# Will this change to a Trainium2 kernel pass its check?

The kernel runs 3 model parts in a row (gptneo, difft, gpt2xl) on the 8 cores of one Trainium2 chip. It is written with Tile and Bass and kept as a source tree under src/, which a build step joins into one file. The check builds it, runs it in the instruction-level simulator with the race detector on, and compares the outputs with a reference. The source before the change passes.

## The change

~~~diff
--- a/src/order.py
+++ b/src/order.py
@@ -3,22 +3,20 @@
 d.load
 gA.stat gA.norm
 gA.qkv*2 gA.attn*1 gB.stat*1 gA.qkv*1 gA.attn*1 gA.qkv*1 gB.stat*2 gA.qkv*2 gA.attn*1 gB.stat
-+g_wo +g_wup rank
++g_wo +g_wup +g_wdown rank
 vec.turn gA.attn*1 gB.norm*5 gA.attn*1 gB.norm*5 gA.attn gB.norm
 g.own d.const
 gA.wo
 """
 REST = """
-gB.qkv*2 gB.attn*1 gB.qkv*1 gA.mid*2
-+g_wdown
-gB.attn*1 gB.qkv*1 gA.mid gB.qkv
+gB.qkv*2 gB.attn*1 gB.qkv*1 gA.mid*2 gB.attn*1 gB.qkv*1 gA.mid gB.qkv
 gB.attn*2 gA.up*2
 +x_k0
-gB.attn*1 gA.up*2 gB.attn*1 gA.up*2 gB.attn*1 gA.up*2 gB.attn
+gB.attn*1 gA.up*2 gB.attn*1 gA.up*2
++x_k1
+gB.attn*1 gA.up*2 gB.attn
 gB.wo
-gA.up*6 x.cache*4 gB.mid*1 gA.up gB.mid*1
-+x_k1
-gA.down*1 gB.mid gA.down x.cache*3
+gA.up*6 x.cache*4 gB.mid*1 gA.up gB.mid*1 gA.down*1 gB.mid gA.down x.cache*3
 gB.up*4 gA.fin*2
 +d_wqkv +d_wo
 gB.up*2 gA.fin gB.up*6 dA.qkv*1 gB.up*2 dA.qkv x.cache gB.up
@@ -32,13 +30,14 @@
 +x_wqkv +x_wo +x_v1
 dB.qkv*1 dA.fin dB.attn*1 dB.qkv dA.rows dB.attn*1 dC.qkv*1 dB.attn*1 dC.qkv gB.rows
 x.bias
-dC.attn*1 dB.attn*1 gC.rows x.qkv*1 dC.attn*1 dB.attn dC.attn*1
-dB.wo x.qkv dC.attn
+dC.attn*1 dB.attn*1 gC.rows dC.attn*1 dB.attn
+dB.wo
+dC.attn*1 x.qkv*1 dC.attn x.qkv
 dC.wo
-dB.mid*1 x.attn*2 dB.mid x.attn*3 dC.mid*1 x.attn*1
+dB.mid*1 x.attn*1 dB.mid x.attn*4 dC.mid*1 x.attn*1
 dC.mid x.attn
 +x_wup
-dB.up*1 x.wo dB.up
+dB.up*2 x.wo dB.up
 +x_wdown
 dC.up
 dB.down*3 x.up*1 dB.down x.up
@@ -48,6 +47,6 @@
 x.fin
 """
 TEXTS = (START, REST)
-GATED = {"g_wdown", "x_k0", "x_k1", "d_wqkv", "d_wo", "x_v0", "d_wgu", "d_wdown", "x_wqkv", "x_wo", "x_v1", "x_wup", "x_wdown"}
-FAST = GATED | {"g_wo", "g_wup"}
+GATED = {"x_k0", "x_k1", "d_wqkv", "d_wo", "x_v0", "d_wgu", "d_wdown", "x_wqkv", "x_wo", "x_v1", "x_wup", "x_wdown"}
+FAST = GATED | {"g_wo", "g_wup", "g_wdown"}
 
~~~

## Review

The diff moves the prefetches g_wdown and x_k1 earlier, drops g_wdown from GATED, and reorders x.qkv, x.attn and dB.up in src/order.py. Which files make up src/, so that the code that reads GATED, FAST and the order text can be found?

~~~text
$ wc -l src/*
    1 src/NAME
  206 src/build.py
   86 src/common/arena.py
    1 src/common/bass_.py
   60 src/common/colnorm.py
   23 src/common/consts.py
   27 src/common/ctx.py
   17 src/common/exchange.py
   23 src/common/order.py
   36 src/common/partial.py
    9 src/common/pipeline.py
   16 src/common/root.py
   44 src/common/rownorm.py
   20 src/common/rows.py
   17 src/common/rsqrt.py
   10 src/common/softmax.py
   28 src/common/spread.py
   79 src/common/stream.py
   14 src/common/total.py
   27 src/common/vectors.py
   35 src/common/world.py
   48 src/difft/attention.py
    8 src/difft/config.py
   31 src/difft/enter.py
   15 src/difft/finish.py
   23 src/difft/mlp.py
   54 src/difft/plan.py
   17 src/difft/proj.py
   45 src/difft/qkv.py
   77 src/gpt2xl/attention.py
   32 src/gpt2xl/cache.py
    8 src/gpt2xl/config.py
   42 src/gpt2xl/enter.py
   64 src/gpt2xl/mlp.py
   18 src/gpt2xl/norm.py
   59 src/gpt2xl/plan.py
   33 src/gptneo/attention.py
   11 src/gptneo/config.py
   16 src/gptneo/finish.py
   24 src/gptneo/mlp.py
   52 src/gptneo/norm.py
   51 src/gptneo/plan.py
   17 src/gptneo/proj.py
   17 src/gptneo/qkv.py
    8 src/main.py
   52 src/order.py
   45 src/schedule.py
  116 src/stages.py
 1762 total
~~~

The listing shows the order in src/order.py, its consumers likely in src/schedule.py, src/stages.py and src/common/stream.py. What does the full order text before the change say, so that the moves can be placed between their neighbours?

~~~text
$ cat -n src/order.py | sed -n '1,52p'
1	START = """
2	+g_x01 +g_gb +g_wq +g_wk +g_wv +g_x234 +g_xown
3	d.load
4	gA.stat gA.norm
5	gA.qkv*2 gA.attn*1 gB.stat*1 gA.qkv*1 gA.attn*1 gA.qkv*1 gB.stat*2 gA.qkv*2 gA.attn*1 gB.stat
6	+g_wo +g_wup rank
7	vec.turn gA.attn*1 gB.norm*5 gA.attn*1 gB.norm*5 gA.attn gB.norm
8	g.own d.const
9	gA.wo
10	"""
11	REST = """
12	gB.qkv*2 gB.attn*1 gB.qkv*1 gA.mid*2
13	+g_wdown
14	gB.attn*1 gB.qkv*1 gA.mid gB.qkv
15	gB.attn*2 gA.up*2
16	+x_k0
17	gB.attn*1 gA.up*2 gB.attn*1 gA.up*2 gB.attn*1 gA.up*2 gB.attn
18	gB.wo
19	gA.up*6 x.cache*4 gB.mid*1 gA.up gB.mid*1
20	+x_k1
21	gA.down*1 gB.mid gA.down x.cache*3
22	gB.up*4 gA.fin*2
23	+d_wqkv +d_wo
24	gB.up*2 gA.fin gB.up*6 dA.qkv*1 gB.up*2 dA.qkv x.cache gB.up
25	+x_v0
26	+d_wgu +d_wdown
27	dA.attn*1 gB.down*1 gA.rows*1 dA.attn*1 gB.down*1 gA.rows dA.attn*1 gB.down*1 dA.attn gB.down*1 dA.wo gB.down
28	gC.down*2 dA.mid*1
29	gC.down*1 dA.mid gC.down
30	gB.fin*2 gB.fin dA.up*2 gC.fin*2 dA.up gC.fin dA.down
31	dB.qkv*1
32	+x_wqkv +x_wo +x_v1
33	dB.qkv*1 dA.fin dB.attn*1 dB.qkv dA.rows dB.attn*1 dC.qkv*1 dB.attn*1 dC.qkv gB.rows
34	x.bias
35	dC.attn*1 dB.attn*1 gC.rows x.qkv*1 dC.attn*1 dB.attn dC.attn*1
36	dB.wo x.qkv dC.attn
37	dC.wo
38	dB.mid*1 x.attn*2 dB.mid x.attn*3 dC.mid*1 x.attn*1
39	dC.mid x.attn
40	+x_wup
41	dB.up*1 x.wo dB.up
42	+x_wdown
43	dC.up
44	dB.down*3 x.up*1 dB.down x.up
45	dC.down
46	x.down
47	dB.fin dC.fin dC.rows dB.rows
48	x.fin
49	"""
50	TEXTS = (START, REST)
51	GATED = {"g_wdown", "x_k0", "x_k1", "d_wqkv", "d_wo", "x_v0", "d_wgu", "d_wdown", "x_wqkv", "x_wo", "x_v1", "x_wup", "x_wdown"}
52	FAST = GATED | {"g_wo", "g_wup"}
~~~

The listing shows src/common/stream.py with 79 lines, likely the weight prefetch code. Which queue, tile, and wait does a plus-marked prefetch use, and what does gating mean there?

~~~text
$ cat -n src/common/stream.py | sed -n '1,79p'
1	from concourse import mybir
2	RING = 16
3	DEPTH = 8
4	ROW = 1024
5	class Weight:
6	    def __init__(self, tiles, each):
7	        self.tiles, self.each = tiles, each
8	    def __call__(self, kt):
9	        return self.tiles[kt // self.each][:, kt % self.each, :]
10	def rows(name, shape, dtype, dies, pieces=1):
11	    p, kt, c = shape
12	    each = -(-kt // pieces)
13	    return {f"{name}.{i}": ([p, min(each, kt - i * each), c], dtype, f"+{name}", dies) for i in range(pieces)}
14	class Ring:
15	    def __init__(self, tc):
16	        self.tc, self.turn, self.slot = tc, 0, 0
17	        self.fast = [tc.alloc_semaphore(f"fast{i}") for i in range(RING)]
18	        self.paced = [tc.alloc_semaphore(f"paced{i}") for i in range(DEPTH)]
19	    def send(self, tiles, transfers, fast=False, after=None):
20	        sems, first = self.paced, self.slot
21	        if fast:
22	            sems, first = [self.fast[self.turn % RING]], 0
23	            self.turn += 1
24	        else:
25	            self.slot += len(transfers)
26	        done = {}
27	        with self.tc.tile_critical(done=done) as section:
28	            count = dict.fromkeys(range(len(sems)), 0)
29	            for i, (engine, out, src) in enumerate(transfers):
30	                s = (first + i) % len(sems)
31	                if count[s] and not fast:
32	                    engine.wait_ge(sems[s], count[s])
33	                engine.dma_start(out=out, in_=src).then_inc(sems[s], 16)
34	                count[s] += 16
35	            done |= {(sems[s], n): tiles for s, n in count.items() if n}
36	        if after is not None:
37	            wait = mybir.DependencyInfo(mybir.DependencyClass.Sync, mybir.DependencyReason.DATA)
38	            self.tc.add_manual_dep(section, after.ins.name, wait, reason="the exchanges before it have the DMA engines to themselves")
39	class Stream:
40	    def __init__(self, k):
41	        self.k, self.lists, self.ring, self.weights = k, {}, Ring(k.tc), {}
42	    def add(self, name, *sources, turned=False):
43	        self.lists[name] = sources, turned
44	    def issue(self, name, fast=False, after=None):
45	        nc, a = self.k.nc, self.k.arena
46	        tiles, at, each = [], 0, None
47	        sources, turned = self.lists.pop(name)
48	        while f"{name}.{len(tiles)}" in a.table:
49	            piece = f"{name}.{len(tiles)}"
50	            tile, (p, kt, _) = a.new(piece), a.table[piece][0]
51	            each = each or kt
52	            transfers, col = [], 0
53	            for src in sources:
54	                wide = src.shape[1]
55	                if turned:
56	                    transfers.append((nc.sync, tile[:, :, col : col + wide], src.rearrange("(p k) c -> p k c", p=p)[:, at : at + kt, :]))
57	                else:
58	                    transfers += [(nc.sync, *t) for t in cut(tile, src, p, kt, at, col)]
59	                col += wide
60	            self.ring.send([tile], transfers, turned or fast, after)
61	            tiles.append(tile)
62	            at += kt
63	        self.weights[name] = Weight(tiles, each)
64	def cut(tile, src, p, kt, at, col):
65	    wide, left = src.shape[1], src.shape[0] - at * p
66	    most = ROW // 2
67	    step = max(1, most // wide)
68	    full = min(kt, left // p)
69	    for i in range(0, full, step):
70	        n = min(step, full - i)
71	        rows = src[(at + i) * p : (at + i + n) * p, :].rearrange("(k p) c -> p k c", p=p)
72	        for c in range(0, wide, most):
73	            end = min(c + most, wide)
74	            yield tile[:, i : i + n, col + c : col + end], rows[:, :, c:end]
75	    if full < kt:
76	        rest = left - full * p
77	        for c in range(0, wide, most):
78	            end = min(c + most, wide)
79	            yield tile[:rest, full, col + c : col + end], src[(at + full) * p :, c:end]
~~~

src/common/stream.py shows nc.sync as the queue, a rotation of 16 fast semaphores that counts sends, and a manual wait on an instruction passed as after. It takes each tile from the arena, and the listing shows src/common/arena.py. How does that file place tiles by their birth and last places, and when may two tiles share bytes?

~~~text
$ cat -n src/common/arena.py | sed -n '1,80p'
1	import bisect
2	import math
3	import random
4	from concourse import mybir
5	from src.common.world import F32
6	ALIGN = 32
7	BANK = 2048
8	CAPACITY = 212_800
9	def size_of(shape, dtype, bufs):
10	    per = math.prod(shape[1:]) * mybir.dt.size(dtype)
11	    return (per + ALIGN - 1) // ALIGN * ALIGN * bufs
12	def place(rows, names):
13	    placed, out = [], {}
14	    for name in names:
15	        size, born, dies = rows[name]
16	        at = 0
17	        for off, end, b, d in placed:
18	            if b <= dies and born <= d:
19	                if off - at >= size:
20	                    break
21	                at = max(at, end)
22	        bisect.insort(placed, (at, at + size, born, dies))
23	        out[name] = at
24	    return out, max((p[1] for p in placed), default=0)
25	def pack(rows, limit=0, seeds=8, tries=1500):
26	    best = None
27	    for seed in range(1, seeds + 1):
28	        rng = random.Random(seed)
29	        names = sorted(rows, key=lambda n: ((rows[n][1] - rows[n][2]) * rng.uniform(0.7, 1.3), n))
30	        now = place(rows, names)
31	        for i in range(tries):
32	            best = now if best is None or now[1] < best[1] else best
33	            if best[1] <= limit:
34	                return best
35	            name = rng.choice([n for n in names if now[0][n] + rows[n][0] >= now[1] - BANK])
36	            at = names.index(name)
37	            trial = names[:at] + names[at + 1 :]
38	            trial.insert(rng.randrange(at + 1), name)
39	            then = place(rows, trial)
40	            if then[1] <= now[1] + 3000 * (1 - i / tries) * rng.random():
41	                names, now = trial, then
42	    return best
43	def spans(order):
44	    first, last = {"start": -1, "end": len(order)}, {"start": -1, "end": len(order)}
45	    for i, (stage, _) in enumerate(order):
46	        first.setdefault(stage, i)
47	        last[stage] = i
48	    return first, last
49	def rows_of(order, tables):
50	    first, last = spans(order)
51	    table, rows = {}, {}
52	    for part in tables:
53	        for name, (shape, dtype, born, dies, *rest) in part.items():
54	            assert name not in table, name
55	            bufs = rest[0] if rest else 1
56	            table[name] = (shape, dtype, bufs)
57	            end = max(last[d] for d in (dies if isinstance(dies, tuple) else (dies,)))
58	            rows[name] = (size_of(shape, dtype, bufs), first[born], end)
59	            assert first[born] <= end, name
60	    return table, rows
61	class Arena:
62	    def __init__(self, tc, order, tables, banks):
63	        self.tc, self.banks, self.last = tc, banks, {}
64	        self.table, rows = rows_of(order, tables)
65	        self.offsets, self.high = pack(rows, CAPACITY)
66	        assert self.high <= CAPACITY, f"arena: {self.high} bytes of {CAPACITY}"
67	    def open(self, stack):
68	        self.sb = stack.enter_context(self.tc.tile_pool(name="arena", bufs=1))
69	        self.ps = stack.enter_context(self.tc.psum_pool(name="banks", bufs=1))
70	    def new(self, name):
71	        shape, dtype, bufs = self.table[name]
72	        tile = self.sb.tile(list(shape), dtype, name=name, tag=name, bufs=bufs, offset=self.offsets[name])
73	        self.last[name] = tile
74	        return tile
75	    def get(self, name):
76	        return self.last[name] if name in self.last else self.new(name)
77	    def bank(self, group, shape, dtype):
78	        first, count, each = self.banks[group]
79	        flat = self.ps.tile([128, each * BANK // 4], F32, name=f"ps_{group}", tag=group, bufs=count, offset=first * BANK)
80	        if dtype != F32:
~~~

src/common/arena.py lines 62 to 66 refuse more than 212800 bytes. The listing shows src/gptneo/plan.py. Which birth and death places do the g_wdown, g_wup and neighbouring tiles have?

~~~text
$ cat -n src/gptneo/plan.py | sed -n '1,51p'
1	from src.common import partial, spread, stream as st
2	from src.common.world import BF16, F32, cut
3	from src.gptneo.config import CHUNKS, DH, HEADS, HIDDEN, KT, MT, NORM_PIECES, PARTS, PIECES, WIDTH
4	P = "gptneo_"
5	SPEC = {P + n: cut(2, 1) for n in ("w_q", "w_k", "w_v", "w_up")} | {P + n: cut(2, 0) for n in ("w_o", "w_down")} | {P + "b_up": cut(1, 0)}
6	VECTORS = ("b_o", "g_m", "b_m", "b_down", "b_up")
7	COLS = HEADS * DH
8	TILES = {
9	    "g_mean": ([128, 128], F32, "start", "gB.mid"),
10	    "g_xown": ([80, WIDTH], BF16, "+g_xown", "g.own"),
11	    "g_gb": ([128, 2, KT], BF16, "+g_gb", "+g_gb"),
12	    "g_gbf": ([128, 2, KT], F32, "+g_gb", "gB.norm"),
13	    "g_hT": ([128, KT, 640], BF16, "gA.norm", "gB.qkv"),
14	    "g_qT": ([128, HEADS, 640], BF16, "gA.qkv", "gB.attn"),
15	    "g_kT": ([128, HEADS, 640], BF16, "gA.qkv", "gB.attn"),
16	    "g_v": ([128, 5, COLS], BF16, "gA.qkv", "gB.attn"),
17	    "g_p": ([128, 384], BF16, "gA.attn", "gB.attn", 3),
18	    "g_pT": ([128, 384], BF16, "gA.attn", "gB.attn", 3),
19	    "g_stat": ([128, 3], F32, "gA.attn", "gB.attn", 4),
20	}
21	for n in ("g_wq", "g_wk", "g_wv"):
22	    TILES |= st.rows(n, [128, KT, COLS], BF16, "gB.qkv", 2)
23	TILES |= st.rows("g_wo", [128, HEADS, WIDTH], BF16, "gB.wo")
24	TILES |= st.rows("g_wup", [128, KT, HIDDEN], BF16, "gB.up", 4)
25	TILES |= st.rows("g_wdown", [128, MT, WIDTH], BF16, ("gB.down", "gC.down"), 4)
26	for j in range(5):
27	    s = "AB"[j >= 2]
28	    TILES[f"g_x{j}"] = ([128, WIDTH], BF16, "+g_x01" if j < 2 else "+g_x234", f"g{s}.stat")
29	    TILES[f"g_xn{j}"] = ([128, WIDTH], BF16, f"g{s}.stat", f"g{s}.norm")
30	for s, c in CHUNKS.items():
31	    n = c.name
32	    TILES |= {
33	        f"{n}_res": ([128, c.own, KT], F32, "g.own", "gA.fin" if s == "A" else ("gB.fin", "gC.fin")),
34	        f"{n}_mixT": ([128, HEADS, 8, c.blocks, 16], BF16, f"{n}.attn", f"{n}.wo"),
35	        f"{n}_x1": ([128, c.own, KT], F32, f"{n}.mid", f"{n}.mid"),
36	        f"{n}_hid": ([128, MT, 8, c.own], BF16, f"{n}.up", "gA.down" if s == "A" else ("gB.down", "gC.down")),
37	    }
38	    TILES |= partial.rows(f"{n}1", c, KT, PIECES, f"{n}.wo", f"{n}.mid")
39	    TILES |= spread.rows(n, c, KT, NORM_PIECES, f"{n}.mid", f"{n}.up")
40	for s, (c, _) in PARTS.items():
41	    n = c.name
42	    TILES |= {
43	        f"{n}_y": ([128, c.own, KT], BF16, f"{n}.fin", (f"d{s}.mid", f"{n}.rows")),
44	        f"{n}_rows": ([c.own, WIDTH], BF16, f"{n}.rows", f"{n}.rows"),
45	    }
46	    TILES |= partial.rows(f"{n}2", c, KT, PIECES, f"{n}.down", f"{n}.fin")
47	def loads(stream, ins):
48	    for n in ("w_q", "w_k", "w_v"):
49	        stream.add("g_" + n.replace("_", ""), ins[P + n], turned=True)
50	    for n in ("w_o", "w_up", "w_down"):
51	        stream.add("g_" + n.replace("_", ""), ins[P + n])
~~~

src/gptneo/plan.py gives each tile a first and last stage. The listing shows src/stages.py with 116 lines, a likely consumer of the order. How do lines 80 to 116 pick fast and after from GATED and FAST?

~~~text
$ cat -n src/stages.py | sed -n '80,116p'
80	        return once(lambda: x_mlp.project(k))
81	    if what == "up":
82	        return x_mlp.up(k)
83	    if what == "down":
84	        return x_mlp.down(k)
85	    if what == "fin":
86	        return x_mlp.finish(k)
87	def load(k, stream, tile):
88	    after = LAST["pe"] if tile in GATED else None
89	    if tile == "g_x01":
90	        return g_norm.load(k, stream.ring, range(2))
91	    if tile == "g_x234":
92	        return g_norm.load(k, stream.ring, range(2, 5))
93	    if tile == "g_gb":
94	        return g_norm.load_gains(k, stream.ring)
95	    if tile == "g_xown":
96	        return g_norm.load_own(k)
97	    if tile[:3] in ("x_k", "x_v"):
98	        return x_cache.load(k, stream.ring, tile, after)
99	    return stream.issue(tile, tile in FAST, after)
100	def make(k, stream):
101	    single = {
102	        "rank": lambda: k.find_rank(),
103	        "vec.turn": lambda: (k.vec.turn(0), k.vec.turn(1)),
104	        "d.load": lambda: d_enter.load(k),
105	        "d.const": lambda: d_enter.constants(k),
106	    }
107	    def stage(name):
108	        if name[0] == "+":
109	            return once(lambda: load(k, stream, name[1:]))
110	        if name in single:
111	            return once(single[name])
112	        head, what = name.split(".")
113	        if head == "x":
114	            return gpt2xl(k, what)
115	        return (gptneo if head[0] == "g" else difft)(k, head[1:], what)
116	    return stage
~~~

src/stages.py lines 88 and 99 show that leaving GATED drops the added dependency on the last instruction kept under LAST, and that g_wdown stays fast. How many sends do the loads in src/gptneo/norm.py make, and are they fast, so that g_wdown's place in the rotation of 16 can be counted?

~~~text
$ cat -n src/gptneo/norm.py | sed -n '1,52p'
1	from src.common import bass_ as bs
2	from src.common.rownorm import RowNorm
3	from src.common.world import ALU, BF16, OWN
4	from src.gptneo.config import CHUNKS, EPS, KT, WIDTH
5	def load(k, ring, blocks):
6	    for j in blocks:
7	        t = k.arena.new(f"g_x{j}")
8	        ring.send([t], [(k.nc.sync, t[:], k.ins["gptneo_x"][j * 128 : (j + 1) * 128, :])], fast=True)
9	def load_gains(k, ring):
10	    t = k.arena.new("g_gb")
11	    ring.send([t], [(k.nc.sync, t[:, i, :], k.ins[f"gptneo_{n}"][:].rearrange("(p k) -> p k", p=128)) for i, n in enumerate(("g_a", "b_a"))], fast=True)
12	    k.nc.scalar.copy(out=k.arena.new("g_gbf")[:], in_=t[:])
13	def load_own(k):
14	    nc, x, t = k.nc, k.ins["gptneo_x"], k.arena.new("g_xown")
15	    me = nc.gpsimd.partition_id()
16	    for j in range(5):
17	        nc.gpsimd.dma_start(out=t[j * OWN : (j + 1) * OWN, :], in_=x[bs.ds(me * OWN + j * 128, OWN), :])
18	def standard(k, chunk):
19	    norm = RowNorm(k, 128, WIDTH, EPS)
20	    for j in chunk.range:
21	        xn = k.arena.new(f"g_xn{j}")
22	        norm.sums(k.arena.get(f"g_x{j}")[:], "a" if j == chunk.range[-1] else "v", xn[:])
23	        yield
24	    norm.root()
25	    for i, j in enumerate(chunk.range):
26	        norm.apply(i, k.arena.get(f"g_x{j}")[:], k.arena.get(f"g_xn{j}")[:])
27	def run(k, chunk):
28	    nc, a = k.nc, k.arena
29	    gb, hT = a.get("g_gbf"), a.get("g_hT")
30	    for kt in range(KT):
31	        ps = a.bank(("tp", "at")[kt % 2], [128, chunk.tokens], BF16)
32	        for i, j in enumerate(chunk.range):
33	            xn = a.get(f"g_xn{j}")[:].rearrange("t (p k) -> t k p", k=KT)
34	            nc.tensor.transpose(ps[:, i * 128 : (i + 1) * 128], xn[:, kt, :], a.get("ident")[:])
35	        k.evac(hT[:, kt, chunk.span], ps[:], scale=gb[:, 0, kt : kt + 1], bias=gb[:, 1, kt : kt + 1], on="av"[kt % 2])
36	        yield
37	def residual(k):
38	    nc, a = k.nc, k.arena
39	    t, bo = a.get("g_xown"), k.vec["gptneo_b_o"]
40	    res = [a.new(f"{c.name}_res") for c in CHUNKS.values()]
41	    for half in range(2):
42	        ps = a.bank("tp", [128, 8, 80], BF16)
43	        for i in range(8):
44	            kt = half * 8 + i
45	            nc.tensor.transpose(ps[:, i, :], t[:, kt * 128 : (kt + 1) * 128], a.get("ident")[:80, :80])
46	        at = 0
47	        for c, r in zip(CHUNKS.values(), res):
48	            ks = slice(half * 8, half * 8 + 8)
49	            bias = bo[:, ks].unsqueeze(1).to_broadcast([128, c.own, 8])
50	            nc.vector.tensor_tensor(out=r[:, :, ks], in0=ps[:, :, at : at + c.own].rearrange("p m t -> p t m"), in1=bias, op=ALU.add)
51	            at += c.own
52	        yield
~~~

src/gptneo/norm.py and src/gptneo/plan.py give fast turns 0 to 15 as g_x01 2, g_gb 1, g_wq, g_wk and g_wv 6, g_x234 3, g_wo 1, g_wup 3; thus g_wup.3 takes fast0 and g_wdown fast1 to fast4, reused without the gate. The reorder also moves turns of x.attn around dB.mid. What does src/gpt2xl/attention.py do in each turn?

~~~text
$ cat -n src/gpt2xl/attention.py | sed -n '1,77p'
1	from src.common.exchange import GATHER, at_once
2	from src.common.world import ACT, ALU, AX, BF16, F32
3	from src.gpt2xl.cache import groups
4	from src.gpt2xl.config import DH, GROUPS, PAIRS, PAST, SCALE, SEQS, TOKENS
5	def projections(k):
6	    nc, a = k.nc, k.arena
7	    mine, out = a.get("x_mine"), a.new("x_qkvT")
8	    nc.gpsimd.tensor_tensor(out=a.new("x_res")[:], in0=a.get("x_in")[:TOKENS], in1=a.get("x_bo")[:], op=ALU.add)
9	    ps = a.bank("tp", [128, 3, PAIRS, SEQS], BF16)
10	    for i in range(3):
11	        for j in range(PAIRS):
12	            at = i * 1600 + j * 128
13	            nc.tensor.transpose(ps[:, i, j, :], mine[:, at : at + 128], a.get("ident")[:SEQS, :SEQS])
14	    nc.vector.tensor_copy(out=out[:], in_=ps[:])
15	    return out
16	def scores(k, qkvT):
17	    nc, a = k.nc, k.arena
18	    kT, q2, qk = a.get("x_kT"), a.new("x_q2"), a.new("x_qk")
19	    flat = lambda i: qkvT[:, i, :, :].rearrange("p j b -> p (j b)")
20	    nc.gpsimd.memset(q2[:], 0.0)
21	    for h, rows in enumerate((slice(0, 64), slice(64, 128))):
22	        nc.vector.tensor_scalar(out=q2[rows, :, h], in0=flat(0)[rows], scalar1=SCALE, scalar2=None, op0=ALU.mult)
23	    nc.vector.tensor_tensor(out=qk[:], in0=flat(0), in1=flat(1), op=ALU.mult)
24	    st = a.bank("at", [128, 2, GROUPS], F32)
25	    for i, (g, half, heads) in enumerate(groups()):
26	        if i % 26 == 0:
27	            yield
28	        n = (heads.stop - heads.start) * DH
29	        nc.tensor.matmul(st[:, :, g], lhsT=kT[:n, g, :], rhs=q2[:n, g, :], start=True, stop=True)
30	    new = a.bank("at", [GROUPS, 2], F32)
31	    nc.tensor.matmul(new[:], lhsT=qk[:], rhs=a.get("x_half")[:], start=True, stop=True)
32	    sT, s = a.new("x_sT"), a.new("x_s")
33	    nc.vector.tensor_copy(out=sT[:], in_=st[:])
34	    yield
35	    ps = a.bank("tp", [GROUPS, 2, PAST], F32)
36	    for h in range(2):
37	        nc.tensor.transpose(ps[:, h, :], sT[:, h, :], a.get("ident32")[:])
38	    nc.vector.tensor_copy(out=s[:, :, :PAST], in_=ps[:])
39	    nc.vector.tensor_copy(out=s[:, :, PAST], in_=new[:])
40	    return s
41	def softmax(k, s):
42	    nc, a = k.nc, k.arena
43	    e, p, stat = a.new("x_e"), a.new("x_p"), a.new("x_stat")
44	    nc.vector.tensor_reduce(out=stat[:, 0, :], in_=s[:], axis=AX.X, op=ALU.max, negate=True)
45	    for h in range(2):
46	        nc.scalar.activation(out=e[:, h, :], in_=s[:, h, :], func=ACT.Exp, bias=stat[:, 0, h : h + 1], scale=1.0, accum_out=stat[:, 1, h : h + 1])
47	    nc.vector.reciprocal(out=stat[:, 2, :], in_=stat[:, 1, :])
48	    nc.vector.tensor_tensor(out=p[:], in0=e[:], in1=stat[:, 2, :].unsqueeze(2).to_broadcast([GROUPS, 2, PAST + 1]), op=ALU.mult)
49	    return p
50	def mix(k, p, qkvT):
51	    nc, a = k.nc, k.arena
52	    v, pT, new, newv, out = (a.get("x_v0"), a.get("x_v1")), a.new("x_pT"), a.new("x_new"), a.new("x_newv"), a.new("x_mixT")
53	    yield
54	    ps = a.bank("tp", [PAST, 2, GROUPS], BF16)
55	    for h in range(2):
56	        nc.tensor.transpose(ps[:, h, :], p[:, h, :PAST], a.get("ident")[:GROUPS, :GROUPS])
57	    nc.vector.tensor_copy(out=pT[:], in_=ps[:])
58	    nc.vector.tensor_copy(out=new[:], in_=p[:, :, PAST:].to_broadcast([GROUPS, 2, DH]))
59	    pn = a.bank("tp", [128, GROUPS], BF16)
60	    nc.tensor.transpose(pn[:], new[:].rearrange("g h e -> g (h e)"), a.get("ident")[:GROUPS, :GROUPS])
61	    nc.vector.tensor_tensor(out=newv[:], in0=pn[:], in1=qkvT[:, 2, :, :].rearrange("p j b -> p (j b)"), op=ALU.mult)
62	    o = a.bank("at", [128, GROUPS, 2], F32)
63	    for i, (g, half, heads) in enumerate(groups()):
64	        if i % 26 == 0:
65	            yield
66	        n = (heads.stop - heads.start) * DH
67	        nc.tensor.matmul(o[:n, g, :], lhsT=v[half][:, heads, :].rearrange("s h e -> s (h e)"), rhs=pT[:, :, g], start=True, stop=True)
68	    full = (PAIRS - 1) * SEQS
69	    nc.gpsimd.memset(out[64:, full:], 0.0)
70	    nc.vector.tensor_tensor(out=out[:64], in0=o[:64, :, 0], in1=newv[:64], op=ALU.add)
71	    nc.vector.tensor_tensor(out=out[64:, :full], in0=o[64:, :full, 1], in1=newv[64:, :full], op=ALU.add)
72	    return out
73	def run(k):
74	    qkvT = projections(k)
75	    s = yield from scores(k, qkvT)
76	    out = yield from mix(k, softmax(k, s), qkvT)
77	    at_once(k, k.arena.new("x_mixall")[:], out[:], GATHER, "x")
~~~

Whether a section on a reused semaphore is ordered after the earlier section's waits is open. src/common/stream.py line 27 opens tile_critical with a done map of semaphores and counts. What do the pages in docs/ say about done= and about the use of one semaphore by several sections?

~~~text
$ grep -rnE 'done=|done map|done semaphore|tile_critical' docs
(library or docs, not printed)
~~~

The new order puts turns of dC.attn on both sides of dB.wo and of the first x.qkv turn. Which PSUM banks does src/difft/attention.py keep open across its yields?

~~~text
$ cat -n src/difft/attention.py | sed -n '1,48p'
1	from src.common.ctx import chain
2	from src.common.pipeline import rounds
3	from src.common.rsqrt import rsqrt
4	from src.common.softmax import exp_rows
5	from src.common.world import ACT, ALU, BF16, F32
6	from src.difft.config import DQ, DV, EPS, PAIR
7	def odds(k, i):
8	    nc, a = k.nc, k.arena
9	    qT, kT, ident = a.get("d_qT"), a.get("d_kT"), a.get("ident")
10	    nk = (i + 1) * 128
11	    e, st, p = a.new("d_e"), a.new("d_stat"), a.new("d_p")
12	    for c in range(PAIR):
13	        s = a.bank("at", [128, nk], F32)
14	        nc.tensor.matmul(s, lhsT=qT[:, c, i * 128 : nk], rhs=kT[:, c, :nk], start=True, stop=False)
15	        nc.tensor.matmul(s[:, i * 128 :], lhsT=ident[:], rhs=a.get("mask_causal")[:], start=False, stop=True)
16	        exp_rows(k, s, e[:, c, :nk], st[:, c, :])
17	    nc.vector.reciprocal(out=st[:, :, 2:3], in_=st[:, :, 1:2])
18	    nc.vector.tensor_tensor(out=st[:, 1, 2:3], in0=st[:, 1, 2:3], in1=a.get("d_cut")[:, 0:1], op=ALU.mult)
19	    nc.vector.tensor_scalar(out=e[:, 1, :nk], in0=e[:, 1, :nk], scalar1=st[:, 1, 2:3], scalar2=None, op0=ALU.mult)
20	    nc.vector.scalar_tensor_tensor(out=p[:, :nk], in0=e[:, 0, :nk], scalar=st[:, 0, 2:3], in1=e[:, 1, :nk], op0=ALU.mult, op1=ALU.subtract)
21	    return p
22	def run(k, chunk):
23	    nc, a = k.nc, k.arena
24	    v, ident = a.get("d_v"), a.get("ident")
25	    mixT = a.new(f"{chunk.name}_mixT")
26	    def turn(i, p):
27	        pt = a.bank("tp", [128, (i + 1) * 128], BF16)
28	        for b in range(i + 1):
29	            nc.tensor.transpose(pt[:, b * 128 : (b + 1) * 128], p[:, b * 128 : (b + 1) * 128], ident[:])
30	        pT = a.new("d_pT")
31	        k.evac(pT[:, : (i + 1) * 128], pt, on="a")
32	        return (pT,)
33	    def mix(i, pT):
34	        m = a.bank("at", [128, DV], F32)
35	        chain(nc, m, [(pT[:, b * 128 : (b + 1) * 128], v[:, b, :]) for b in range(i + 1)])
36	        mix, ms = a.new("d_mix"), a.new("d_ms")
37	        nc.scalar.activation(out=mix[:, 1, :], in_=m, func=ACT.Square, accum_out=ms[:, 0:1])
38	        nc.vector.tensor_scalar(out=ms[:, 0:1], in0=ms[:, 0:1], scalar1=1.0 / DV, scalar2=EPS, op0=ALU.mult, op1=ALU.add)
39	        rsqrt(k, ms[:, 1:2], ms[:, 0:1])
40	        nc.vector.scalar_tensor_tensor(out=mix[:, 0, :], in0=m, scalar=ms[:, 1:2], in1=a.get("d_gh")[:], op0=ALU.mult, op1=ALU.mult)
41	        return (mix,)
42	    def settle(i, mix):
43	        mt = a.bank("tp", [DQ, PAIR, 128], BF16)
44	        for c in range(PAIR):
45	            nc.tensor.transpose(mt[:, c, :], mix[:, 0, c * DQ : (c + 1) * DQ], ident[:])
46	        k.evac(mixT[:, :, :, i - chunk.first, :], mt.rearrange("p c (r t) -> p c r t", r=8), on="a")
47	        return ()
48	    yield from rounds([(i,) for i in chunk.range], lambda i: (odds(k, i),), turn, mix, settle)
~~~

src/common/stream.py reuses a done semaphore across sections, and src/difft/attention.py allocates and drains its banks inside one turn. The search in docs pointed to docs/trainium-docs/programming-models/02-tile.md, lines 118 to 160, on sections with done. How is a second section on a reused semaphore ordered, with no gate?

~~~text
$ cat -n docs/trainium-docs/programming-models/02-tile.md | sed -n '116,172p'
(library or docs, not printed)
~~~

For a semaphore listed in done=, 02-tile.md line 157 says that an increment in a later section, made by the core itself, is held until the count of the section before it is complete. The move of dB.wo ahead of the third dC.attn turn depends on what dB.wo holds when it ends. Which banks does src/common/partial.py open, where does it drain them, and where does it send?

~~~text
$ cat -n src/common/partial.py | sed -n '1,36p'
1	from src.common.ctx import chain
2	from src.common.exchange import SCATTER, opened
3	from src.common.world import BF16, F32
4	def rows(name, chunk, tiles, pieces, made, used):
5	    each = chunk.own * tiles // pieces
6	    out = {}
7	    for i in range(pieces):
8	        out[f"{name}_sent{i}"] = ([128, 8, each], BF16, made, used)
9	        out[f"{name}_got{i}"] = ([128, 8, each], BF16, made, used)
10	    return out
11	def shaped(ps, act):
12	    return ps if act.ndim == 2 else ps.rearrange("p (r o) -> p r o", r=act.shape[1])
13	def run(k, chunk, w, acts, tiles, name, pieces, on="a"):
14	    nc, a = k.nc, k.arena
15	    n = chunk.tokens
16	    per = tiles // pieces
17	    each = max(e for e in range(1, per + 1) if per % e == 0 and e * n <= 512)
18	    turns = 0
19	    for piece in range(pieces):
20	        sent = a.new(f"{name}_sent{piece}")
21	        out = sent[:].rearrange("p s (m o) -> p s m o", m=per)
22	        def unit(m0):
23	            nonlocal turns
24	            ps = a.bank("mm", [128, each, n], F32)
25	            for g in range(each):
26	                m = piece * per + m0 + g
27	                chain(nc, shaped(ps[:, g, :], acts[0]), [(w(kk)[:, m * 128 : (m + 1) * 128], x) for kk, x in enumerate(acts)])
28	            k.evac(out[:, :, m0 : m0 + each, :], ps.rearrange("p g (s o) -> p s g o", s=8), on=on[turns % len(on)])
29	            turns += 1
30	        for m0 in range(0, per - each, each):
31	            unit(m0)
32	            yield
33	        with opened(k, [a.new(f"{name}_got{piece}")[:]], (chunk.name, piece)) as send:
34	            unit(per - each)
35	            send(0, sent[:], SCATTER)
36	        yield
~~~

src/common/partial.py lines 24 to 35 drain each mm bank and open and close each collective inside one turn. No wait cycle appears there. Placement inside 212800 bytes was not computed, and Tile's release of overlapping arena tiles was not read. Does the changed kernel pass the check?

## Verdict

1. The change loads g_wdown in START without the gate, loads x_k1 earlier and moves turns of x.qkv, x.attn, dB.up and dB.wo.
2. Semaphores: stream.py lines 22 and 23 rotate 16 fast semaphores. The send order is unchanged; g_wdown takes fast1 to fast4 after g_x1, g_gb, g_wq.0 and g_wq.1. The gate (stages.py line 88) is gone, but these semaphores are listed in done=, and by 02-tile.md line 157 the core's own increment in a later section is then held until the count of the section before it is complete. Closed.
3. Memory, the weightiest: arena.py lines 57 to 66 recompute lifetimes and place tiles again. g_wdown now meets g_xown and g_xn2 to g_xn4; it already met g_hT, g_wq, g_wup and gA's partials at the old gA.mid. A new peak is unlikely. The packing was not run and the Tile release code was not read: open, likely harmless.
4. PE and banks: dB.attn and dC.attn keep their relative order. difft/attention.py lines 13 to 46 and partial.py lines 24 to 28 drain banks within a turn. x.attn asks for its at bank st in its first turn but first writes it in its second, which stands before the last turn of dB.mid in the old order and after it in the new, and drains it after that turn in both; the split 1+4+1 equals 2+3+1.
5. Exchanges: dB.wo, x.qkv and dC.wo keep their order. Collective internals were not read: open, likely harmless.

Forecast: passes.

## The check

~~~text
tile_stack_gptneo_difft_gpt2xl.py: 46 modules, 1602 lines
Relative error of output 0 in the simulator: 4.206e-03
Relative error of output 1 in the simulator: 5.975e-03
Relative error of output 2 in the simulator: 7.243e-03
1 passed
~~~

## What the pass rests on

The changed kernel passed. The place of g_wdown in the arena follows from its first stage in src/gptneo/plan.py line 25, through src/common/stream.py line 13, so a later declared first stage could let it share bytes with g_wq or g_hT. What does docs/trainium-docs/programming-models/02-tile.md say of tiles at overlapping offsets in one pool?

~~~text
$ grep -rnE 'offset=|waiting for tile slot|overlapping tile|shares? bytes' docs/trainium-docs/programming-models/02-tile.md
(library or docs, not printed)
~~~

The changed order is now in src/order.py. Line 815 of lib/concourse/tile_rust.pyi shows a pool option on reuse waits. What do the lines around it say of pools and tiles?

~~~text
$ cat -n lib/concourse/tile_rust.pyi | sed -n '755,816p'
(library or docs, not printed)
~~~

02-tile.md line 48 covers tiles placed with offset=: the first write to such a tile waits for the last use of every tile that was written before it on the same bytes. If that last use in turn depends on the new tile, the waits form a cycle. Which lines of src/gptneo/mlp.py read g_wup and g_wdown?

~~~text
$ cat -n src/gptneo/mlp.py | sed -n '1,24p'
1	from src.common import partial
2	from src.common.ctx import chain
3	from src.common.spread import gathered
4	from src.common.world import ACT, F32
5	from src.gptneo.config import KT, MT, NORM_PIECES, PARTS, PIECES, WHOLE
6	AHEAD = 2
7	def up(k, chunk):
8	    nc, a, n = k.nc, k.arena, chunk.name
9	    hid, w, b = a.new(f"{n}_hid"), k.w["g_wup"], k.vec["gptneo_b_up"]
10	    x = gathered(k, n, KT, NORM_PIECES)
11	    for m0 in range(0, MT, AHEAD):
12	        ms = range(m0, m0 + AHEAD)
13	        outs = [a.bank("mm", [128, 8, chunk.own], F32) for _ in ms]
14	        for lo, hi in ((0, KT // 2), (KT // 2, KT)):
15	            for m, out in zip(ms, outs):
16	                chain(nc, out, [(w(kt)[:, m * 128 : (m + 1) * 128], x(kt)) for kt in range(lo, hi)], lo == 0, hi == KT)
17	                if hi == KT:
18	                    nc.scalar.activation(out=hid[:, m, :, :], in_=out, func=ACT.Gelu_apprx_tanh, bias=b[:, m : m + 1], scale=1.0)
19	                yield
20	def down(k, part):
21	    a = k.arena
22	    chunk, own = PARTS[part]
23	    hid = a.get(f"{WHOLE[part]}_hid")
24	    yield from partial.run(k, chunk, k.w["g_wdown"], [hid[:, m, :, own] for m in range(MT)], KT, f"{chunk.name}2", PIECES)
~~~

src/common/stream.py line 13 and src/gptneo/plan.py lines 24 and 25 give g_wup and g_wdown four pieces of 4 times 1024 and 2 times 2048 two-byte numbers per partition, 8192 bytes per partition each. How does the passed src/order.py order gA.down against gB.up, for a cycle on PE?

~~~text
$ cat -n src/order.py | sed -n '1,28p'
1	START = """
2	+g_x01 +g_gb +g_wq +g_wk +g_wv +g_x234 +g_xown
3	d.load
4	gA.stat gA.norm
5	gA.qkv*2 gA.attn*1 gB.stat*1 gA.qkv*1 gA.attn*1 gA.qkv*1 gB.stat*2 gA.qkv*2 gA.attn*1 gB.stat
6	+g_wo +g_wup +g_wdown rank
7	vec.turn gA.attn*1 gB.norm*5 gA.attn*1 gB.norm*5 gA.attn gB.norm
8	g.own d.const
9	gA.wo
10	"""
11	REST = """
12	gB.qkv*2 gB.attn*1 gB.qkv*1 gA.mid*2 gB.attn*1 gB.qkv*1 gA.mid gB.qkv
13	gB.attn*2 gA.up*2
14	+x_k0
15	gB.attn*1 gA.up*2 gB.attn*1 gA.up*2
16	+x_k1
17	gB.attn*1 gA.up*2 gB.attn
18	gB.wo
19	gA.up*6 x.cache*4 gB.mid*1 gA.up gB.mid*1 gA.down*1 gB.mid gA.down x.cache*3
20	gB.up*4 gA.fin*2
21	+d_wqkv +d_wo
22	gB.up*2 gA.fin gB.up*6 dA.qkv*1 gB.up*2 dA.qkv x.cache gB.up
23	+x_v0
24	+d_wgu +d_wdown
25	dA.attn*1 gB.down*1 gA.rows*1 dA.attn*1 gB.down*1 gA.rows dA.attn*1 gB.down*1 dA.attn gB.down*1 dA.wo gB.down
26	gC.down*2 dA.mid*1
27	gC.down*1 dA.mid gC.down
28	gB.fin*2 gB.fin dA.up*2 gC.fin*2 dA.up gC.fin dA.down
~~~

src/order.py lines 19 to 22 put gA.down, which reads g_wdown by src/gptneo/mlp.py line 24, ahead of the gB.up turns, which read g_wup by line 9. The loads of both now stand together in line 6. If g_wdown is laid on the bytes of g_wup, does the build find a cycle between the new write and the PE order?

The function pack in src/common/arena.py, through place, keeps the early g_wdown on bytes apart from tiles alive with it, among them g_wup, so its load waits for no later reader. The patch lays each piece of g_wdown, 8192 bytes per partition, on the same piece of g_wup. Its first write must then wait for the last gB.up read, while the PE order puts gA.down, which needs that write, ahead of gB.up. The build should stop with a deadlock on tile slots or releases.

~~~diff
--- a/src/common/arena.py
+++ b/src/common/arena.py
@@ -63,6 +63,7 @@
         self.tc, self.banks, self.last = tc, banks, {}
         self.table, rows = rows_of(order, tables)
         self.offsets, self.high = pack(rows, CAPACITY)
+        self.offsets |= {f"g_wdown.{i}": self.offsets[f"g_wup.{i}"] for i in range(4)}
         assert self.high <= CAPACITY, f"arena: {self.high} bytes of {CAPACITY}"
     def open(self, stack):
         self.sb = stack.enter_context(self.tc.tile_pool(name="arena", bufs=1))
~~~

Deadlock, likely found by Tile's scheduler at the build: the g_wdown load waits for the release of g_wup by gB.up, and gB.up waits on PE behind gA.down, which needs g_wdown.

~~~text
tile_stack_gptneo_difft_gpt2xl.py: 46 modules, 1603 lines
E   concourse.bass_interp.DeadlockException: Deadlock detected!
E   Tile x_half_3651 (needed by I-3652, InstMemset from src/gpt2xl/enter.py:12) is waiting for a slot of tag 'x_half' (without tag= or offset=, a tile's tag is its name) of pool 'arena' (bufs=1); live tiles on the bytes of that tag's free slots: d_sin_222.
E   Tile x_mixT_4274 (needed by I-4405, InstMemset from src/gpt2xl/attention.py:69) is waiting for a slot of tag 'x_mixT' (without tag= or offset=, a tile's tag is its name) of pool 'arena' (bufs=1); live tiles on the bytes of that tag's free slots: mask_causal_104.
E   Tile g_wdown.0_596 (needed by I-5774, InstRemoteWaitInc from src/common/stream.py:27) is waiting for a slot of tag 'g_wdown.0' (without tag= or offset=, a tile's tag is its name) of pool 'arena' (bufs=1); live tiles on the bytes of that tag's free slots: g_wup.0_547.
E   Tile x_bqkv_3655 (needed by I-3656, InstDMACopy from src/gpt2xl/enter.py:19) is waiting for a slot of tag 'x_bqkv' (without tag= or offset=, a tile's tag is its name) of pool 'arena' (bufs=1); live tiles on the bytes of that tag's free slots: gB_res_773.
E   Tile x_q2_4142 (needed by I-4144, InstMemset from src/gpt2xl/attention.py:20) is waiting for a slot of tag 'x_q2' (without tag= or offset=, a tile's tag is its name) of pool 'arena' (bufs=1); live tiles on the bytes of that tag's free slots: d_cut_800.
E   Tile d_wqkv.1_1806 (needed by I-5809, InstRemoteWaitInc from src/common/stream.py:27) is waiting for a slot of tag 'd_wqkv.1' (without tag= or offset=, a tile's tag is its name) of pool 'arena' (bufs=1); live tiles on the bytes of that tag's free slots: gA_all1_1007.
E   Tile dA1_all0_1850 (needed by I-1852, InstRemoteDMABroadcastHostgenTriggerAnt from src/common/exchange.py:10) is waiting for a slot of tag 'dA1_all0' (without tag= or offset=, a tile's tag is its name) of pool 'arena' (bufs=1); live tiles on the bytes of that tag's free slots: gB1_got0_1321.
E   Tile d_wqkv.0_1793 (needed by I-5804, InstRemoteWaitInc from src/common/stream.py:27) is waiting for a slot of tag 'd_wqkv.0' (without tag= or offset=, a tile's tag is its name) of pool 'arena' (bufs=1); live tiles on the bytes of that tag's free slots: gA_hid_1141.
E   Tile d_wo.0_1820 (needed by I-5814, InstRemoteWaitInc from src/common/stream.py:27) is waiting for a slot of tag 'd_wo.0' (without tag= or offset=, a tile's tag is its name) of pool 'arena' (bufs=1); live tiles on the bytes of that tag's free slots: gB1_got1_1360.
E   Tile gB2_got0_2407 (needed by I-2408, InstRemoteDMABroadcastHostgenTriggerAnt from src/common/exchange.py:10) is waiting for a slot of tag 'gB2_got0' (without tag= or offset=, a tile's tag is its name) of pool 'arena' (bufs=1); live tiles on the bytes of that tag's free slots: x_k1_1249.
E   If tiles on the same bytes must be live at the same time, give one of them other bytes, for example with offset= or a larger ring window.
Core 0 deadlocked waiting for tile slot x_half_3651 (space=SB, bytes=4096, tag=Some("x_half_arena_95")) in I-3652
Core 0 deadlocked waiting for tile slot x_mixT_4274 (space=SB, bytes=20480, tag=Some("x_mixT_arena_95")) in I-4405
Core 0 deadlocked waiting for tile slot g_wdown.0_596 (space=SB, bytes=1048576, tag=Some("g_wdown.0_arena_95")) in I-5774
Core 0 deadlocked waiting for tile slot x_bqkv_3655 (space=SB, bytes=307200, tag=Some("x_bqkv_arena_95")) in I-3656
Core 0 deadlocked waiting for tile slot x_bqkv_3655 (space=SB, bytes=307200, tag=Some("x_bqkv_arena_95")) in I-3657
Core 0 deadlocked waiting for tile slot x_bqkv_3655 (space=SB, bytes=307200, tag=Some("x_bqkv_arena_95")) in I-3658
Core 0 deadlocked waiting for tile slot x_q2_4142 (space=SB, bytes=40960, tag=Some("x_q2_arena_95")) in I-4144
Core 0 deadlocked waiting for tile slot d_wqkv.1_1806 (space=SB, bytes=884736, tag=Some("d_wqkv.1_arena_95")) in I-5809
Core 0 deadlocked waiting for tile slot dA1_all0_1850 (space=SB, bytes=393216, tag=Some("dA1_all0_arena_95")) in I-1852
Core 0 deadlocked waiting for tile slot d_wqkv.0_1793 (space=SB, bytes=884736, tag=Some("d_wqkv.0_arena_95")) in I-5804
Core 0 deadlocked waiting for tile slot d_wo.0_1820 (space=SB, bytes=786432, tag=Some("d_wo.0_arena_95")) in I-5814
Core 0 deadlocked waiting for tile slot gB2_got0_2407 (space=SB, bytes=524288, tag=Some("gB2_got0_arena_95")) in I-2408
(cores stuck: [0]; every core's waits and its program are in check.log)
1 failed
~~~

## Why

In src/common/arena.py, place (lines 17 to 21) gives tiles with intersecting stage spans separate bytes. Moving +g_wdown into START lengthened the span of g_wdown, and the changed kernel passed. The try laid each g_wdown piece on the matching g_wup piece; the build then ended in a deadlock, with g_wdown.0 waiting for bytes on which g_wup.0 was live. These two spans met before the change too, so the try bears out the separate bytes, not the earlier load itself. The runs do not isolate the removed gate, the reused semaphores fast1 to fast4, the x_k1 move or the reordered stages.

To carry away: with gA.down, which reads g_wdown, ahead of gB.up, which reads g_wup, separate bytes for these weights held, and shared bytes ended in a deadlock.

Read before the verdict: src/order.py:1-52, src/common/stream.py:1-79, src/common/arena.py:1-80, src/gptneo/plan.py:1-51, src/stages.py:80-116, src/gptneo/norm.py:1-52, src/gpt2xl/attention.py:1-77, src/difft/attention.py:1-48, docs/trainium-docs/programming-models/02-tile.md:116-172, src/common/partial.py:1-36.
